# Will this change to a Trainium2 kernel pass its check?

The kernel runs 3 model parts in a row (gemma1b, dsv2, olmo1) on the 8 cores of one Trainium2 chip. It is written with Tile and Bass and kept as a source tree under src/, which a build step joins into one file. The check builds it, runs it in the instruction-level simulator with the race detector on, and compares the outputs with a reference. The source before the change passes.

## The change

~~~diff
--- a/src/dsv2/inputs.py
+++ b/src/dsv2/inputs.py
@@ -15,18 +15,20 @@
 def load_tiles(k, name, k0, k1, after=()):
     out = {"w_q": "d_wq_raw", "w_lift": "d_lift", "w_o": "d_wo"}[name]
     k.m.setdefault(("loaded", out), []).append(k.stream.load(k.sb[out][:, k0:k1, :], tiles(k.ins[f"dsv2_{name}"], k0, k1), after))
-def load_up(k, name, *starts, after=()):
+def load_up(k, name, *starts, after=(), ahead=None):
     for k0 in starts:
         out = k.sb[f"d_{name}"][:, FF * k0 : FF * (k0 + 4)].rearrange("p (c m n) -> p c m n", m=2, n=FF)
-        k.m.setdefault(f"d_{name}", []).append(k.stream.load(out, row_pairs(k.ins[f"dsv2_w_{name}"], k0 // 2, k0 // 2 + 2), after))
+        src, step = row_pairs(k.ins[f"dsv2_w_{name}"], k0 // 2, k0 // 2 + 2), 1 if ahead else 2
+        pairs = [(out[:, c : c + step], src[:, c : c + step]) for c in range(0, 2, step)]
+        k.m.setdefault(f"d_{name}", []).append(k.stream.pieces(pairs, after, ahead=ahead))
 def zero_down(k):
     for rows in (slice(32, 64), slice(64, 128)):
         k.pool.wait(k.pool.last)
         k.m["d_down zeros"] = k.pool.done(k.nc.gpsimd.memset(k.sb["d_down"][rows, 5, :], 0.0))
-def load_down(k, after):
+def load_down(k, after=()):
     for j in range(6):
         rows = 128 if j < 5 else HIDDEN[5][1]
         src = k.ins["dsv2_w_down"][128 * j : 128 * j + rows, :]
         ready = [after, k.m["folded"], k.m["d_down zeros"], k.m["d_prob", 1, 1] if j == 4 else None]
-        k.m.setdefault("d_down", []).append(k.stream.load(k.sb["d_down"][0:rows, j, :], src, ready, run=1024))
+        k.m.setdefault(("d_down", j // 3), []).append(k.stream.load(k.sb["d_down"][0:rows, j, :], src, ready, run=1024, ahead=3))
 
--- a/src/dsv2/mlp.py
+++ b/src/dsv2/mlp.py
@@ -38,9 +38,9 @@
 def down(k, g, n, bank, parts=(0, 1)):
     sb, (i, quad) = k.sb, divmod(n, 2)
     y = k.banks.acc(bank, 128, 512).rearrange("p (s c) -> p s c", s=4)
-    k.pe.wait(k.m["d_down"], k.banks.free[bank] if parts[0] == 0 else None)
+    k.pe.wait(k.banks.free[bank] if parts[0] == 0 else None)
     for part in parts:
-        k.pe.wait(k.m["d_hid", g, part])
+        k.pe.wait(k.m["d_down", part], k.m["d_hid", g, part])
         for j in range(3 * part, 3 * part + 3):
             w = sb["d_down"][:, j, :].rearrange("p (s i c) -> p i s c", s=8, i=2)[:, i, 4 * quad : 4 * quad + 4, :]
             t = mm(k, y, sb[f"d_hid{g}"][:, j, :], w, j == 0, j == 5, mark=j == 3 * part + 2)
--- a/src/dsv2/plan.py
+++ b/src/dsv2/plan.py
@@ -29,6 +29,6 @@
     row("D", 1024, ("d_a", [128, FF + PAD], BF))
     row("D", 3584, ("y1_tok", [128, 2, 256], BF), *((f"d_hid{g}", [128, 6, EACH], BF) for g in range(GROUPS)), ("x2b", [128, 2, 256], BF))
     row("D", 7680, ("y1f", [48, 256], BF))
-    for name, place_ in (("src0", 12800), ("src1", 17408), ("dst0", 8704), ("dst1", 32768)):
+    for name, place_ in (("src0", 27136), ("src1", 17408), ("dst0", 8704), ("dst1", 32768)):
         row("D", place_, (f"d_y_{name}", [128, 8, 2, EACH], BF))
 
--- a/src/olmo1/plan.py
+++ b/src/olmo1/plan.py
@@ -9,10 +9,10 @@
     row("D", 36864, ("o_v1", [128, 16, 128], BF))
     row("D", 21504, ("o_v2", [128, 16, 128], BF))
     row("D", 50368, ("o_wo", [128, 16, 256], BF))
-    at = row("D", 27168, ("o_e", [96, 128], F32), ("o_qk", [128, 4, 48], BF),
+    at = row("D", 13312, ("o_e", [96, 128], F32), ("o_qk", [128, 4, 48], BF),
              ("o_vT", [128, 96], F32), ("o_q", [128, 96], BF), ("o_qxk", [128, 96], F32))
-    assert at <= 31232
+    assert at <= 15360
     row("D", 8704, ("o_pb", [96, 1024], BF), ("o_pT", [128, 8, 96], BF))
-    row("D", 25632, ("o_cg", [128, 16, 48], BF))
+    row("D", 15360, ("o_cg", [128, 16, 48], BF))
     row("D", 31232, ("o_s", [128, 96], F32))
 
--- a/src/phases/dsv2.py
+++ b/src/phases/dsv2.py
@@ -11,11 +11,10 @@
     if sent == "kvT":
         inputs.load_tiles(k, "w_o", 0, 16, k.m["kvT", 0].ready)
         inputs.load_up(k, "gate", 8, 12)
-    elif sent == "d_mix":
-        inputs.load_up(k, "up", 0, after=[k.m["d_mix", 0].read, k.m["w parts", 1].read])
+        inputs.load_up(k, "up", 0, 4, after=k.m["w parts", 1].read, ahead=2)
     else:
-        inputs.load_up(k, "up", 4, 8, 12, after=k.m["xg", 0].read)
-        inputs.load_down(k, k.m["d_mix", 1].read)
+        inputs.load_up(k, "up", 8, 12, after=k.m["xg", 0].read)
+        inputs.load_down(k)
 def projections(k, g, banks):
     project.rotary(k, g, banks[0])
     for part, bank in zip((2, 0), banks[1:]):
@@ -58,7 +57,6 @@
     project.query(k, 1, 1, banks[3])
     for h in (0, 1):
         attend.mix(k, 0, h, h)
-    stream_behind(k, "d_mix")
     take_projections(k, 1, banks, (7, 2))
     for g in (0, 1):
         finish.spread_rows(k, g)
@@ -86,10 +84,9 @@
         attend.turn_probs(k, 1, h, bank)
     for h, bank in ((0, 6), (1, 7)):
         attend.mix(k, 1, h, bank)
-    stream_behind(k, "mixes")
+    stream_behind(k, "xg")
     act_tables.use(k, "exp tanh")
     g_mlp.down_part(k, 2, 1, 1, True)
-    out.seed(k, 1, 4)
     g_mlp.down_part(k, 2, 2, 5, False)
     finish.turn_all_rows(k, 0, (6, 7))
     finish.turn_all_rows(k, 1, (6, 7))
--- a/src/phases/last.py
+++ b/src/phases/last.py
@@ -10,17 +10,14 @@
     mlp.up(k, 0, 0, 1)
     mlp.hidden(k, 0, 0)
     for n in range(3):
-        inputs.load_keys(k, n, k.m["up done", 2])
+        inputs.load_keys(k, n, k.m["up done", 2], 5)
+    project.prepare(k)
     mlp.up(k, 0, 1, 0)
     mlp.turn_hidden(k, 0, 0, True)
-    out.w_o(k, 1, 4)
-    out.take(k, 1, 4)
-    mlp.up(k, 0, 1, 1, 0, 4)
-    out.send(k, 1, 4, 5)
-    mlp.up(k, 0, 1, 1, 4)
+    mlp.up(k, 0, 1, 1)
     mlp.hidden(k, 0, 1)
-    stream_for_olmo1(k)
     banks = (6, 7, 4, 5)
+    out.seed(k, 1, 0)
     for n in (0, 1):
         mlp.down(k, 0, n, banks[n], (0,))
     mlp.turn_hidden(k, 0, 1, False)
@@ -29,60 +26,66 @@
     for n in range(4):
         mlp.down(k, 0, n, banks[n], (1,))
     mlp.send_first(k)
-    finish.start(k, 2, 6)
-    finish.late_scale(k, 7)
+    out.w_o(k, 1, 0)
+    stream_for_olmo1(k)
+    out.take(k, 1, 0)
+    turn_keys(k, (6,), 0, on_act=True)
+    out.send(k, 1, 0, 3)
 def stream_for_olmo1(k):
     for i in range(3):
-        inputs.load_projection(k, i, [k.m["rows", "y0_0"], k.m["rows", "y0_1"], k.m["down 1", 2], k.m["seeded", 1]])
+        inputs.load_projection(k, i, [k.m["rows", "y0_0"], k.m["rows", "y0_1"], k.m["down 1", 2], k.m["seeded", 1]], 5)
     for part in (0, 1):
-        inputs.load_values(k, part, [k.m["query", 1, 1], k.m["kn", 1, 1], k.m["d_v", 1]])
+        inputs.load_values(k, part, [k.m["query", 1, 1], k.m["kn", 1, 1], k.m["d_v", 1]], 5)
     for part in (2, 3):
-        inputs.load_values(k, part, k.m["d_out", 1])
+        inputs.load_values(k, part, k.m["d_out", 1], 5)
 def second_group(k):
-    project.prepare(k)
+    turn_keys(k, (7, 4, 5, 6), 1, 2, 3, 4)
+    finish.start(k, 2, 1)
+    turn_keys(k, (7, 4), 5, 6)
+    finish.late_scale(k, 2)
+    mlp.first_rows(k, 5, 6)
+    project.send(k)
+    turn_keys(k, (7, 4), 7, 8)
+    finish.late_end(k, 2)
+    turn_keys(k, (5, 6, 7), 9, 10, 11)
     out.scales(k, 1)
+    finish.turn_rows(k, 2, (4, 5))
+    for part in (4, 5):
+        inputs.load_values(k, part, [k.m["y0 read"], k.m["y", 2].read], 5)
     mlp.up(k, 1, 0, 0)
-    finish.late_end(k, 5)
-    finish.turn_rows(k, 2, (6, 7))
-    for part in (4, 5):
-        inputs.load_values(k, part, [k.m["y0 read"], k.m["y", 2].read])
     mlp.up(k, 1, 0, 1)
     mlp.hidden(k, 1, 0)
-    mlp.first_rows(k, 7, 6)
-    project.send(k)
+    mlp.rows(k, 0, 6)
+def olmo1(k):
+    project.center(k, 4)
     mlp.up(k, 1, 1, 0)
+    project.token_scales(k, 4)
     mlp.turn_hidden(k, 1, 0, True)
+    project.project(k, 5)
+    project.spread_scales(k, 4)
     mlp.up(k, 1, 1, 1)
     mlp.hidden(k, 1, 1)
     inputs.load_wo(k, [k.m["d_up", 1, 1, 1], k.m["d_mix", 1].read])
-    turn_keys(k, (4, 5), 0, 1)
-    mlp.turn_hidden(k, 1, 1, True)
-    turn_keys(k, (6, 7, 4, 5), 2, 3, 4, 5, 6, 7, 8)
-    mlp.rows(k, 0, 6)
-def olmo1(k):
-    project.center(k, 4)
-    turn_keys(k, (7, 5), 9, 10, on_act=True)
-    project.token_scales(k, 4)
-    mlp.down(k, 1, 0, 0)
-    project.project(k, 5)
-    project.spread_scales(k, 4)
-    mlp.down(k, 1, 1, 1)
     project.rotate(k, 4, 5)
-    turn_keys(k, (7,), 11)
-    mlp.down(k, 1, 2, 2)
+    mlp.down(k, 1, 0, 6, (0,))
+    mlp.down(k, 1, 1, 7, (0,))
     for name in ("y0_0", "y0_1", "y0_2"):
         k.finished.output(k.sp, name)
     attend.scores(k, 0, 96, 4)
-    attend.turn_scores(k, 4, 5, 6)
-    attend.softmax(k, 5, 6)
-    mlp.down(k, 1, 3, 3)
-    attend.turn_probs(k, (5, 7), 6)
+    mlp.turn_hidden(k, 1, 1, True)
+    attend.turn_scores(k, 4, 5, 2)
+    attend.softmax(k, 5, 2)
+    for n, bank in ((0, 6), (1, 7)):
+        mlp.down(k, 1, n, bank, (1,))
+    attend.turn_probs(k, (5, 3), 2)
+    mlp.down(k, 1, 2, 6)
     attend.mix(k, 0, 4)
     attend.mix(k, 1, 4)
-    mlp.rows(k, 1, 6, (0,))
-    warm(k, 3, 4)
+    mlp.down(k, 1, 3, 7)
+    mlp.rows(k, 1, 0, (0,))
+    warm(k, 3, 1)
     o_out.w_o(k, 4)
-    mlp.rows(k, 1, 7, (1,))
+    mlp.rows(k, 1, 0, (1,))
 def dsv2_mlp_and_olmo1(k):
     first_group(k)
     second_group(k)
~~~

## Review

Which files make up src/, so that the placement, stream and wait code that the change touches can be located?

~~~text
$ wc -l src/*
     1 src/NAME
   206 src/build.py
     3 src/common/act_tables.py
    41 src/common/arena.py
    10 src/common/banks.py
   114 src/common/consts.py
    28 src/common/exchange.py
    19 src/common/finished.py
    35 src/common/kit.py
    29 src/common/lanes.py
    38 src/common/norms.py
    28 src/common/ops.py
    32 src/common/softmax.py
    24 src/common/stream.py
     7 src/common/warm.py
    35 src/dsv2/attend.py
     8 src/dsv2/config.py
    47 src/dsv2/fold.py
    31 src/dsv2/inputs.py
    37 src/dsv2/lift.py
    86 src/dsv2/mlp.py
    46 src/dsv2/out.py
    33 src/dsv2/plan.py
    57 src/dsv2/project.py
    40 src/gemma1b/attend.py
    10 src/gemma1b/config.py
    63 src/gemma1b/finish.py
    67 src/gemma1b/inputs.py
    61 src/gemma1b/mlp.py
    95 src/gemma1b/out.py
    33 src/gemma1b/plan.py
    65 src/gemma1b/qkv.py
    20 src/gemma1b/tables.py
    73 src/gemma1b/turn_x.py
    37 src/main.py
    73 src/olmo1/attend.py
     5 src/olmo1/config.py
    15 src/olmo1/inputs.py
    11 src/olmo1/keys.py
    11 src/olmo1/out.py
    17 src/olmo1/plan.py
    58 src/olmo1/project.py
   124 src/phases/attention.py
    99 src/phases/dsv2.py
     4 src/phases/keys.py
    90 src/phases/last.py
    72 src/phases/mlp.py
    12 src/schedule.py
  2150 total
~~~

The listing gave src/dsv2/plan.py 33 lines, and the change moves d_y_src0 there from 12800 to 27136. Which tiles and offsets does row D hold for dsv2?

~~~text
$ cat -n src/dsv2/plan.py | sed -n '1,33p'
1	from src.common.kit import BF, F32
2	from src.dsv2.config import EACH, FF, GROUPS, PAD
3	def place(k):
4	    row = k.sb.row
5	    row("C", 0, ("pair_gains", [9, 256], BF))
6	    row("C", 0, ("d_wq", [128, 9, 384], BF), ("d_wkv", [128, 9, 192], BF), ("d_lift", [128, 4, 512], BF), ("d_wo", [128, 16, 256], BF),
7	        ("d_down", [128, 6, 2048], BF))
8	    at = row("C", 24704, ("d_wq_raw", [128, 16, 384], BF), ("d_wkv_raw", [128, 16, 192], BF))
9	    assert at <= k.sb.at["d_down"] + 5 * 4096
10	    row("A", 0, ("d_gate", [128, 16 * FF], BF), ("d_up", [128, 16 * FF], BF))
11	    at = row("D", 43712, *((f"yr{h}", [128, 8, 11, 16], BF) for h in (0, 1)),
12	             *((f"kvT{h}", [128, 512], BF) for h in (0, 1)), *((f"kv_src{h}", [128, 64], BF) for h in (0, 1)),
13	             *((f"k_raw{h}", [128, 128], BF) for h in (0, 1)))
14	    at = row("D", at, ("qn", [128, 2, 256], BF), ("q_raw", [128, 256], BF), ("q_rot", [128, 256], BF), ("d_t1", [128, 128], F32),
15	        ("d_t2", [128, 128], F32), ("d_cosT", [128, 256], BF), ("d_sinT", [128, 256], BF), ("d_mix_src", [128, 2, 128], BF),
16	        ("k_rot", [128, 256], BF), ("kn", [128, 2, 256], BF), ("fold", [128, 384], F32))
17	    assert k.sb.at["fold"] == 58304 and at <= 60096
18	    row("D", 56768, ("fold2", [128, 384], F32))
19	    row("D", 60096, ("x2", [128, 2, 256], F32))
20	    row("D", 0, ("lat_sq0", [128, 4, 128], BF), ("lat_r0", [128, 128], F32), ("d_prob0", [128, 2, 128], F32), ("d_probn0", [128, 2, 128], BF),
21	        ("d_probT0", [128, 2, 128], BF), ("d_v", [128, 2, 256], BF), ("d_mix0", [128, 8, 2, 128], BF))
22	    row("D", 8704, ("lat_sq1", [128, 4, 128], BF), ("lat_r1", [128, 128], F32), ("d_probn1", [128, 2, 256], BF), ("d_probT1", [128, 2, 256], BF))
23	    row("D", 13312, ("d_mix1", [128, 8, 2, 128], BF))
24	    row("D", 49344, ("xg1", [128, 8, 258], BF))
25	    row("C", 41088, ("d_prob1", [128, 2, 256], F32))
26	    row("D", 27136, ("xg0", [128, 8, 258], BF), ("xg_src", [128, 2, 258], BF))
27	    row("D", 2560, ("x2_sq", [128, 2, 256], BF))
28	    row("D", 42176, ("d_th", [128, 384], F32))
29	    row("D", 1024, ("d_a", [128, FF + PAD], BF))
30	    row("D", 3584, ("y1_tok", [128, 2, 256], BF), *((f"d_hid{g}", [128, 6, EACH], BF) for g in range(GROUPS)), ("x2b", [128, 2, 256], BF))
31	    row("D", 7680, ("y1f", [48, 256], BF))
32	    for name, place_ in (("src0", 12800), ("src1", 17408), ("dst0", 8704), ("dst1", 32768)):
33	        row("D", place_, (f"d_y_{name}", [128, 8, 2, EACH], BF))
~~~

The listing gave src/phases/last.py 90 lines, which the change reorders heavily. What is the old order of calls there?

~~~text
$ cat -n src/phases/last.py | sed -n '1,80p'
1	from src.common.warm import warm
2	from src.dsv2 import mlp, out
3	from src.gemma1b import finish
4	from src.olmo1 import attend, inputs, project
5	from src.olmo1 import out as o_out
6	from src.phases.keys import turn_keys
7	def first_group(k):
8	    out.scales(k, 0)
9	    mlp.up(k, 0, 0, 0)
10	    mlp.up(k, 0, 0, 1)
11	    mlp.hidden(k, 0, 0)
12	    for n in range(3):
13	        inputs.load_keys(k, n, k.m["up done", 2])
14	    mlp.up(k, 0, 1, 0)
15	    mlp.turn_hidden(k, 0, 0, True)
16	    out.w_o(k, 1, 4)
17	    out.take(k, 1, 4)
18	    mlp.up(k, 0, 1, 1, 0, 4)
19	    out.send(k, 1, 4, 5)
20	    mlp.up(k, 0, 1, 1, 4)
21	    mlp.hidden(k, 0, 1)
22	    stream_for_olmo1(k)
23	    banks = (6, 7, 4, 5)
24	    for n in (0, 1):
25	        mlp.down(k, 0, n, banks[n], (0,))
26	    mlp.turn_hidden(k, 0, 1, False)
27	    for n in (2, 3):
28	        mlp.down(k, 0, n, banks[n], (0,))
29	    for n in range(4):
30	        mlp.down(k, 0, n, banks[n], (1,))
31	    mlp.send_first(k)
32	    finish.start(k, 2, 6)
33	    finish.late_scale(k, 7)
34	def stream_for_olmo1(k):
35	    for i in range(3):
36	        inputs.load_projection(k, i, [k.m["rows", "y0_0"], k.m["rows", "y0_1"], k.m["down 1", 2], k.m["seeded", 1]])
37	    for part in (0, 1):
38	        inputs.load_values(k, part, [k.m["query", 1, 1], k.m["kn", 1, 1], k.m["d_v", 1]])
39	    for part in (2, 3):
40	        inputs.load_values(k, part, k.m["d_out", 1])
41	def second_group(k):
42	    project.prepare(k)
43	    out.scales(k, 1)
44	    mlp.up(k, 1, 0, 0)
45	    finish.late_end(k, 5)
46	    finish.turn_rows(k, 2, (6, 7))
47	    for part in (4, 5):
48	        inputs.load_values(k, part, [k.m["y0 read"], k.m["y", 2].read])
49	    mlp.up(k, 1, 0, 1)
50	    mlp.hidden(k, 1, 0)
51	    mlp.first_rows(k, 7, 6)
52	    project.send(k)
53	    mlp.up(k, 1, 1, 0)
54	    mlp.turn_hidden(k, 1, 0, True)
55	    mlp.up(k, 1, 1, 1)
56	    mlp.hidden(k, 1, 1)
57	    inputs.load_wo(k, [k.m["d_up", 1, 1, 1], k.m["d_mix", 1].read])
58	    turn_keys(k, (4, 5), 0, 1)
59	    mlp.turn_hidden(k, 1, 1, True)
60	    turn_keys(k, (6, 7, 4, 5), 2, 3, 4, 5, 6, 7, 8)
61	    mlp.rows(k, 0, 6)
62	def olmo1(k):
63	    project.center(k, 4)
64	    turn_keys(k, (7, 5), 9, 10, on_act=True)
65	    project.token_scales(k, 4)
66	    mlp.down(k, 1, 0, 0)
67	    project.project(k, 5)
68	    project.spread_scales(k, 4)
69	    mlp.down(k, 1, 1, 1)
70	    project.rotate(k, 4, 5)
71	    turn_keys(k, (7,), 11)
72	    mlp.down(k, 1, 2, 2)
73	    for name in ("y0_0", "y0_1", "y0_2"):
74	        k.finished.output(k.sp, name)
75	    attend.scores(k, 0, 96, 4)
76	    attend.turn_scores(k, 4, 5, 6)
77	    attend.softmax(k, 5, 6)
78	    mlp.down(k, 1, 3, 3)
79	    attend.turn_probs(k, (5, 7), 6)
80	    attend.mix(k, 0, 4)
~~~

o_cg moves to D 15360 and o_e to D 13312, both over d_mix1, which spans D 13312 to 17408; d_y_src0 moves to D 27136, over xg0. Hazards named: these overlaps and the lost d_mix waits of up and down loads. What does olmo1 prepare write now that it runs before w_o of group 1?

~~~text
$ cat -n src/olmo1/project.py | sed -n '1,58p'
1	from src.common.kit import ALU, BF, F32, X
2	from src.common.norms import column_sums, over_tiles, over_tokens, pooled_end, pooled_start, squares
3	from src.common.ops import copy, mm, stt, ts, tt
4	def prepare(k):
5	    sb, dve = k.sb, k.dve
6	    temp = sb.tiny("o_rot_t", [128, 128], F32)
7	    dve.wait(k.m["tables"], k.m["gains"])
8	    a = ts(dve, temp[:], k.c["ident"], k.g["cos"], ALU.mult)
9	    dve.wait(a)
10	    k.m["o_rot"] = stt(dve, sb.tiny("o_rot", [128, 128], BF)[:], k.c["swap128"], k.g["sin"], temp[:], ALU.mult, ALU.add)
11	    mask = sb.tiny("o_mask", [96, 8], F32)
12	    by_slot = k.c["ident"][0:96, 0:96].rearrange("p (h m j) -> p j h m", h=2, j=4)
13	    k.m["o_mask"] = dve.done(k.nc.vector.tensor_reduce(out=mask[:].rearrange("p (j h) -> p j h", h=2), in_=by_slot, axis=X, op=ALU.add))
14	    k.pool.wait(k.pool.last)
15	    k.m["ones_f"] = k.pool.done(k.nc.gpsimd.memset(sb.tiny("ones_f", [128, 1], F32)[:], 1.0))
16	def send(k):
17	    k.m["y1T"] = k.exchange.gather(k.sb["y1T"][:].rearrange("p r m t -> p r (m t)"), k.sb["y1_first"][:].rearrange("p m t -> p (m t)"), "R p f -> S p R f",
18	                                     after=[k.m["y1 first"]])
19	def center(k, bank):
20	    sb, y = k.sb, k.sb["y1T"][:].rearrange("p r m t -> p (r m) t")
21	    mean, t = column_sums(k, bank, [y[:, j, :] for j in range(16)], sb["over2048"][:], [k.m["y1T"], k.m["over2048"]])
22	    k.dve.wait(k.m["y1T"], t)
23	    k.m["o_cg"], k.m["o_sq"] = [], []
24	    for i in (slice(0, 8), slice(8, 16)):
25	        c = k.banks.free[bank] = tt(k.dve, sb["o_c"][:, i, :], y[:, i, :], over_tiles(mean, 8), ALU.subtract)
26	        k.dve.wait(c)
27	        k.m["o_cg"].append(tt(k.dve, sb["o_cg"][:, i, :], sb["o_c"][:, i, :], over_tokens(k.g["o_a"][:, i], 48), ALU.mult))
28	        k.m["o_sq"].append(squares(k, sb["o_c"][:, i, :], c, sb["o_sq"][:, i, :]))
29	def project(k, bank):
30	    out = k.banks.acc(bank, 128, 288).rearrange("p (t b) -> p t b", t=6)
31	    k.pe.wait(k.banks.free[bank], k.m["eps"])
32	    mm(k, k.banks.acc(bank, 128, 288), k.sb["ones"][:], k.sb["zero"][:].to_broadcast([128, 288]), True, False)
33	    for piece in (0, 1):
34	        k.pe.wait(k.m["o_cg"][piece], [k.m["o_w", i][2 * piece : 2 * piece + 2] for i in range(3)])
35	        for part in range(6):
36	            for j in range(8 * piece, 8 * piece + 8):
37	                t = mm(k, out[:, part, :], k.sb["o_w"][:, part // 2, j, 128 * (part % 2) : 128 * (part % 2) + 128], k.sb["o_cg"][:, j, :],
38	                       False, part == 5 and j == 15, mark=j == 15)
39	    k.m["o_qkv"] = t
40	def token_scales(k, bank):
41	    k.m["o_total"] = pooled_start(k, k.sb["o_sq"][:], k.m["o_sq"], k.sb.tiny("o_total", [48, 1], F32)[:], 2048, bank)
42	def spread_scales(k, bank):
43	    scale, t = pooled_end(k, k.sb["o_total"][:], k.m["o_total"], bank)
44	    k.dve.wait(t)
45	    k.m["o_scale"] = k.banks.free[bank] = copy(k.dve, k.sb.tiny("o_scale", [128, 48], F32)[:], scale)
46	def rotate(k, bank, qkv_bank):
47	    sb, dve = k.sb, k.dve
48	    qkv = k.banks.acc(qkv_bank, 128, 288).rearrange("p (t b) -> p t b", t=6)
49	    dve.wait(k.m["o_qkv"], k.m["o_scale"])
50	    a = tt(dve, sb["o_qk"][:], qkv[:, 0:4, :], over_tiles(sb["o_scale"][:], 4), ALU.mult)
51	    k.m["o_vT"] = k.banks.free[qkv_bank] = tt(dve, sb["o_vT"][:].rearrange("p (h b) -> p h b", h=2), qkv[:, 4:6, :], over_tiles(sb["o_scale"][:], 2), ALU.mult)
52	    k.pe.wait(a, k.m["o_rot"], k.banks.free[bank])
53	    rot = k.banks.acc(bank, 128, 192)
54	    t = mm(k, rot, sb["o_rot"][:], sb["o_qk"][:].rearrange("p a b -> p (a b)"), True, True, mark=True)
55	    dve.wait(t)
56	    k.m["o_q"] = copy(dve, sb["o_q"][:], rot[:, 0:96])
57	    dve.wait(k.m["o_q"])
58	    k.m["o_qxk"] = k.banks.free[bank] = tt(dve, sb["o_qxk"][:], sb["o_q"][:], rot[:, 96:192], ALU.mult)
~~~

prepare writes tiny tiles o_rot_t, o_rot, o_mask and ones_f, none in row D, on DVE and pool. o_cg is written on DVE after a PE mark of column_sums. Which gemma1b tiles does row D place?

~~~text
$ cat -n src/gemma1b/plan.py | sed -n '1,33p'
1	from src.common.kit import BF, F32
2	from src.gemma1b.config import EACH, FF, GROUPS, KT, OWN, PAD
3	BLOCK = 8704
4	def place(k):
5	    row = k.sb.row
6	    row("A", 0, ("x_tok", [128, 3, 1152], BF), ("xT", [128, 9, 384], BF), ("w_k", [128, 9, 256], BF), ("w_v", [128, 9, 256], BF),
7	        ("w_q", [128, 9, 256], BF), ("w_o", [128, 2, 1152], BF),
8	        *((f"w_{way}{a}", [128 - 64 * a, 1152], BF) for way in ("src", "dst") for a in (0, 1)))
9	    row("B", 0, ("w_gate", [128, KT * FF + PAD], BF), ("w_up", [128, KT * FF + PAD], BF), ("w_down", [128, 7, 1152], BF))
10	    row("B", 24576, *((f"y0_side{g}", [128, KT, 128], BF) for g in (0, 1)))
11	    row("D", 43712, ("y0_rows0", [128, 1152], BF))
12	    row("D", 58560, ("y0_rows1", [128, 768], BF))
13	    row("D", 59840, ("pairs", [128, 64], BF), ("pairs8", [64, 32], BF))
14	    k.sb.tiny("y0_rows2", [128, 384], BF)
15	    row("C", 22656, ("junk", [128, 3, 1152], BF), ("x48", [48, 1152], BF))
16	    at = row("D", 0, ("mask", [128, 2, 384], BF), ("cos", [128, 3, 128], BF), ("sin", [128, 3, 128], BF), ("head_gains", [1, 512], BF),
17	             ("ck", [128, 3, 256], F32), ("sk", [128, 3, 256], F32), ("cq", [128, 2, 256], F32), ("sq", [128, 2, 256], F32),
18	             ("kT", [128, 2, 384], BF), ("qT", [128, 2, 192], BF), ("v", [128, 3, 256], BF), ("t1", [128, 2, 256], F32),
19	             ("t2", [128, 2, 256], F32), ("kr", [128, 3, 256], BF), ("prob", [128, 2, 384], F32), ("probn", [128, 2, 384], BF),
20	             ("probT", [128, 3, 192], BF))
21	    at = row("D", at, ("mixT", [128, 2, 192], BF), ("cos_q", [128, 2, 128], BF), ("sin_q", [128, 2, 128], BF))
22	    assert at <= 32768
23	    at = row("D", 32768, ("xo", [128, KT, OWN], BF), ("x1", [128, KT, OWN], F32), ("nsq", [128, KT, OWN], BF), ("yg", [128, KT, OWN], F32))
24	    for g in range(GROUPS):
25	        at = row("D", at, (f"h_src{g}", [128, KT, EACH], BF), (f"yr_src{g}", [128, KT + 2, EACH], BF))
26	    at = row("D", at, ("y0_tok", [16, 1152], BF))
27	    assert at <= 43712
28	    for g in range(GROUPS):
29	        row("D", BLOCK * g + 4096, (f"y_src{g}", [128, 1152], BF), (f"y_dst{g}", [128, 1152], BF))
30	    row("D", BLOCK * 2, ("hT2", [128, 8, KT, EACH], BF), ("hid2", [128, 7, 128], BF), ("gate2", [128, 7, 128], BF))
31	    at = row("D", 43712, *((f"hT{g}", [128, 8, KT, EACH], BF) for g in (0, 1)), *((f"hid{g}", [128, 7, 128], BF) for g in (0, 1)),
32	             ("act1", [128, 2, 128], BF))
33	    assert at <= 58304
~~~

gemma1b row D places xo, x1, nsq, yg, h_src, yr_src and y0_tok from 32768 on. Row C holds d_down from 22656, over d_prob1 at 41088, and load_down no longer waits for the mix of group 1. What marks d_prob?

~~~text
$ cat -n src/dsv2/attend.py | sed -n '1,35p'
1	from src.common.ops import act_copy, copy, mm, turn
2	from src.common.softmax import row_exps, row_probs
3	from src.dsv2.config import SCALE
4	def scores(k, g, h, bank):
5	    sb, rot, keys, q = k.sb, slice(64 * h, 64 * h + 64), 128 * (g + 1), slice(128 * g, 128 * g + 128)
6	    k.pe.wait([(k.m["kn", i, h], k.m["k_rot", i]) for i in range(g + 1)], k.m["query", g, h], k.m["q_rot", g], k.banks.free[bank])
7	    s = k.banks.acc(bank, 128, keys)
8	    mm(k, s, sb["qn"][:, h, q], sb["kn"][:, h, 0:keys], True, False)
9	    mm(k, s, sb["q_rot"][rot, q], sb["k_rot"][rot, 0:keys], False, False)
10	    t = mm(k, s[:, keys - 128 : keys], k.c["ident"], k.c["tri"], False, True, mark=True)
11	    k.m["d_scores", g, h] = (s, t, sb[f"d_prob{g}"][:, h, :], sb[f"d_probn{g}"][:, h, :])
12	def _parts(k, g):
13	    return [k.m["d_scores", g, 0], k.m["d_scores", g, 1]]
14	def exps(k, g, banks):
15	    k.m["d_exps", g] = row_exps(k, f"d{g}", _parts(k, g), SCALE)
16	    for h in (0, 1):
17	        k.banks.free[banks[h]] = k.m["d_exps", g][h]
18	def probs(k, g):
19	    k.m["d_prob", g, 0], k.m["d_prob", g, 1] = row_probs(k, f"d{g}", _parts(k, g), k.m["d_exps", g])
20	def turn_probs(k, g, h, bank):
21	    sb = k.sb
22	    k.pe.wait(k.m["d_prob", g, h], k.banks.free[bank])
23	    for b in range(g + 1):
24	        t = turn(k, k.banks.turn(bank, 128, 128, 128 * b), sb[f"d_probn{g}"][:, h, 128 * b : 128 * b + 128], k.c["ident"], mark=b == g)
25	    k.dve.wait(t)
26	    k.m["d_probT", g, h] = k.banks.free[bank] = copy(k.dve, sb[f"d_probT{g}"][:, h, :], k.banks.turn(bank, 128, 128 * (g + 1)))
27	def mix(k, g, h, bank):
28	    sb, out = k.sb, k.banks.acc(bank, 128, 128)
29	    k.pe.wait(k.m["d_probT", g, h], [k.m["d_v", i] for i in range(g + 1)], k.banks.free[bank])
30	    for b in range(g + 1):
31	        t = mm(k, out, sb["d_v"][:, b, 128 * h : 128 * h + 128], sb[f"d_probT{g}"][:, h, 128 * b : 128 * b + 128], b == 0, b == g, mark=b == g)
32	    k.act.wait(t, k.m["d_mix", 0].read if g else None)
33	    e = k.banks.free[bank] = act_copy(k, sb["d_mix_src"][:, h, :], out)
34	    if h:
35	        k.m["d_mix", g] = k.exchange.gather(sb[f"d_mix{g}"][:], sb["d_mix_src"][:], "R p h t -> S p R h t", after=[e])
~~~

d_prob 1 is the mark of row_probs and the old load_down also waited for d_mix 1 read; mix of group 1 waits for d_mix 0 read on ACT before it overwrites d_mix_src. What do read and ready of a gather mean, and which semaphores and counts does the exchange use?

~~~text
$ cat -n src/common/exchange.py | sed -n '1,28p'
1	from concourse import mybir
2	from src.common.lanes import Mark
3	F32 = mybir.dt.float32
4	class Exchange:
5	    def __init__(self, k):
6	        self.k, self.sends = k, 0
7	        self.all_read = []
8	    def _send(self, after, out, in_, **word):
9	        pool = self.k.pool
10	        pool.wait(after)
11	        n, self.sends = self.sends, self.sends + 1
12	        arrived, read = self.k.tc.alloc_semaphore(f"arrived{n}"), self.k.tc.alloc_semaphore(f"read{n}")
13	        trigger = pool.eng.remote_dma_broadcast_einops(out, in_, remote_sem=arrived, local_sem=read, **word)
14	        mark = Mark(arrived, trigger.ins.remote_sem_inc())
15	        mark.read = Mark(read, pool.eng.remote_dma_broadcast_local_sem_inc)
16	        mark.ready = after
17	        self.all_read.append(mark.read)
18	        return mark
19	    def prime(self):
20	        sb = self.k.sb
21	        if "prime_src" not in sb.tensors:
22	            self.k.m["prime_src"] = self.k.pool.done(self.k.nc.gpsimd.memset(sb.tiny("prime_src", [128, 2], F32)[:], 0.0))
23	        landing = sb.tiny(f"prime{self.sends}", [128, 8, 2], F32)
24	        self.all_read.append(self.gather(landing[:], sb["prime_src"][:], "R p c -> S p R c", after=[self.k.m["prime_src"]]))
25	    def gather(self, out, in_, word=None, after=()):
26	        return self._send(after, out, in_, repeat=word or "R p f -> S R p f")
27	    def scatter(self, out, in_, word, after=()):
28	        return self._send(after, out, in_, rearrange=word)
~~~

A gather or scatter carries one arrived and one read semaphore of its own, so counts are per send. New hazard: the change sends y1T before late_end of group 2, while dst1 at D 32768 lies over xo, x1, nsq and yg. What do late_end and its parts read there?

~~~text
$ cat -n src/gemma1b/finish.py | sed -n '1,63p'
1	from src.common.kit import ALU, F32, I32
2	from src.common.norms import over_tiles, pooled_end, pooled_start, squares, token_scale
3	from src.common.ops import act_copy, copy, tt, turn
4	from src.gemma1b.config import D, EACH, KT
5	from src.gemma1b.mlp import total
6	from src.gemma1b.out import norm_end, norm_room, norm_start, own
7	def start(k, g, bank):
8	    y, ready = total(k, g, bank)
9	    k.banks.free[bank] = norm_start(k, g, y, ready, k.g["g_m2"])
10	def y0_of(k, g):
11	    return k.sb[f"yr_src{g}"][:, 0:9, :]
12	def end(k, g, bank):
13	    sb, y = k.sb, y0_of(k, g)
14	    a = norm_end(k, g, bank)
15	    k.dve.wait(a)
16	    sq, yg = norm_room(k, g)
17	    k.m["y0b", g] = tt(k.dve, y, yg, sb["x1"][:, :, own(g)], ALU.add)
18	    k.m["y0 sq", g] = squares(k, y, k.m["y0b", g], sq)
19	def late_scale(k, bank):
20	    k.m["late scale"] = pooled_start(k, norm_room(k, 2)[0], k.m["norm sq", 2], k.sb["n_total"][:], D, bank)
21	def late_end(k, bank):
22	    sb, yg = k.sb, norm_room(k, 2)[1]
23	    scale, t = pooled_end(k, sb["n_total"][:], k.m["late scale"], bank)
24	    k.dve.wait(k.m["norm gained", 2], t)
25	    a = k.banks.free[bank] = tt(k.dve, yg, yg, over_tiles(scale, KT), ALU.mult)
26	    k.dve.wait(a)
27	    k.m["y0b", 2] = tt(k.dve, y0_of(k, 2), yg, sb["x1"][:, :, own(2)], ALU.add)
28	def scale(k, g, bank):
29	    sb, src = k.sb, k.sb[f"yr_src{g}"]
30	    ones = [sb["twos"][:] if kt < 7 else sb["ones"][:] for kt in range(KT)]
31	    ready = [k.m["y0 sq", g], k.m["twos"]]
32	    scale = src.bitcast(F32)[:].rearrange("p a b -> p (a b)")[:, 72:88]
33	    k.m["y0 scale", g] = token_scale(k, norm_room(k, g)[0], ready, scale, 2048, bank, ones)
34	def send(k, g):
35	    sb, src = k.sb, k.sb[f"yr_src{g}"]
36	    k.m["yr", g] = k.exchange.gather(sb[f"yr{g}"].bitcast(I32)[:].rearrange("p r a b -> p r (a b)"), src.bitcast(I32)[:].rearrange("p a b -> p (a b)"),
37	                                      "R p f -> S p R f", after=[k.m["y0 scale", g], k.m["y0b", g]])
38	def _turn(k, n, src, outs, banks):
39	    done = []
40	    for b, k0, k1, out in ((banks[0], 0, 6, outs[0]), (banks[1], 6, 9, outs[1])):
41	        k.pe.wait(k.banks.free[b])
42	        for kt in range(k0, k1):
43	            t = turn(k, k.banks.turn(b, n, 128, 128 * (kt - k0)), src[:, kt, :], k.c["ident"], mark=kt == k1 - 1)
44	        k.act.wait(t)
45	        e = k.banks.free[b] = act_copy(k, out, k.banks.turn(b, n, 128 * (k1 - k0)))
46	        done.append(e)
47	    return done
48	def spread_rows(k, g):
49	    k.pool.wait(k.m["yr", g], k.m["up done", 2], k.pool.last)
50	    out = k.sb[f"y0_side{g}"][:].rearrange("p k (r t) -> p r k t", r=8)
51	    k.m["y0 side", g] = copy(k.pool, out, k.sb[f"yr{g}"][:, :, 0:9, :])
52	def turn_all_rows(k, g, banks):
53	    sb = k.sb
54	    k.pe.wait(k.m["y0 side", g])
55	    k.act.wait(k.m["y0 side", g], k.m["k_rot", 1], k.m["q_rot", 1])
56	    outs = (sb["y0_rows1"][:], sb["y0_rows2"][:]) if g else (sb["y0_rows0"][:, 0:768], sb["y0_rows0"][:, 768:1152])
57	    k.m["rows", f"y0_{g}"] = _turn(k, 128, sb[f"y0_side{g}"], outs, banks)
58	def turn_rows(k, g, banks):
59	    sb = k.sb
60	    k.pe.wait(k.m["y0b", g])
61	    done = _turn(k, EACH, y0_of(k, g), (sb["y0_tok"][:, 0:768], sb["y0_tok"][:, 768:1152]), banks)
62	    k.m["rows", "y0_2"] = k.exchange.gather(k.rows["y0_2"][:, :, :], sb["y0_tok"][:], after=done)
63	    k.m["y0 read"] = k.m["rows", "y0_2"].read
~~~

The same hazard has a second side in the d_y sends. When is d_y_dst1 sent, on which engine and behind which marks, and where are the d_y sources written?

~~~text
$ cat -n src/dsv2/mlp.py | sed -n '1,80p'
1	import concourse.bass as bass
2	from src.common.kit import ACT, ALU
3	from src.common.ops import act_copy, activate, copy, mm, stt, tt, turn
4	from src.dsv2.config import FF, PAD, PARTS
5	BANKS = ((0, 2), (1, 3))
6	FIRST = 48
7	def pad_hidden(k):
8	    k.pool.wait(k.m["d_prob", 0, 0], k.m["d_prob", 0, 1])
9	    k.m["d_zeros"] = k.pool.done(k.nc.gpsimd.memset(k.sb["d_a"][:, FF : FF + PAD], 0.0))
10	def up(k, g, part, which, k0=0, k1=16):
11	    sb, w, bank, (h0, n) = k.sb, ("d_gate", "d_up")[which], BANKS[part][which], PARTS[part]
12	    k.pe.wait(k.m[w][0], k.m["xg", g], k.banks.free[bank] if k0 == 0 else None)
13	    for kt in range(k0, k1):
14	        k.pe.wait(k.m[w][kt // 4])
15	        t = mm(k, k.banks.acc(bank, 128, n), sb[f"xg{g}"][:, kt // 2, 128 * (kt % 2) : 128 * (kt % 2) + 128],
16	               sb[w][:, FF * kt + h0 : FF * kt + h0 + n], kt == 0, kt == 15, mark=kt == k1 - 1)
17	    k.m["d_up", g, part, which] = t
18	def hidden(k, g, part):
19	    sb, (gate, up_), (h0, n) = k.sb, BANKS[part], PARTS[part]
20	    a, th = sb["d_a"][:, h0 : h0 + n], sb["d_th"][:, 0:n]
21	    k.act.wait(k.m["d_up", g, part, 0], k.m["x2_half", g], k.m.get("d_th free"))
22	    t = activate(k, th, k.banks.acc(gate, 128, n), ACT.Tanh, scale=sb[f"x2_half{g}"][:])
23	    k.dve.wait(t, k.m["turned", 0, part] if g else None)
24	    s = k.banks.free[gate] = k.m["d_th free"] = stt(k.dve, a, th, 1.0, k.banks.acc(gate, 128, n), ALU.add, ALU.mult)
25	    k.dve.wait(s, k.m["d_up", g, part, 1], k.m["x2_square", g])
26	    k.m["d_hid rows", g, part] = k.banks.free[up_] = stt(k.dve, a, k.banks.acc(up_, 128, n), sb[f"x2_square{g}"][:], a, ALU.mult, ALU.mult)
27	def turn_hidden(k, g, part, on_act):
28	    sb, bank = k.sb, BANKS[part][0]
29	    k.pe.wait(k.m["d_hid rows", g, part], k.m["d_zeros"], k.banks.free[bank])
30	    for j in range(3):
31	        at = 128 * (3 * part + j)
32	        t = turn(k, k.banks.turn(bank, 128, 128, 128 * j), sb["d_a"][:, at : at + 128], k.c["ident"], mark=j == 2)
33	    k.m["turned", g, part] = t
34	    out, src = sb[f"d_hid{g}"][:, 3 * part : 3 * part + 3, :], k.banks.turn(bank, 128, 384).rearrange("p (j t) -> p j t", j=3)
35	    lane = k.act if on_act else k.dve
36	    lane.wait(t)
37	    k.m["d_hid", g, part] = k.banks.free[bank] = act_copy(k, out, src) if on_act else copy(k.dve, out, src)
38	def down(k, g, n, bank, parts=(0, 1)):
39	    sb, (i, quad) = k.sb, divmod(n, 2)
40	    y = k.banks.acc(bank, 128, 512).rearrange("p (s c) -> p s c", s=4)
41	    k.pe.wait(k.m["d_down"], k.banks.free[bank] if parts[0] == 0 else None)
42	    for part in parts:
43	        k.pe.wait(k.m["d_hid", g, part])
44	        for j in range(3 * part, 3 * part + 3):
45	            w = sb["d_down"][:, j, :].rearrange("p (s i c) -> p i s c", s=8, i=2)[:, i, 4 * quad : 4 * quad + 4, :]
46	            t = mm(k, y, sb[f"d_hid{g}"][:, j, :], w, j == 0, j == 5, mark=j == 3 * part + 2)
47	    if parts[-1] == 0:
48	        return
49	    src, dst = sb[f"d_y_src{g}"], sb[f"d_y_dst{g}"]
50	    lane, out = (k.dve, k.act)[n % 2], src[:, 4 * quad : 4 * quad + 4, i, :]
51	    lane.wait(t)
52	    e = k.banks.free[bank] = act_copy(k, out, y) if n % 2 else copy(k.dve, out, y)
53	    k.m["d_y part", g, n] = e
54	    if g and quad:
55	        after = [k.m["d_y part", g, n - 1], e, k.m["y1T"]]
56	        k.m["d_y", g, i] = [k.exchange.scatter(dst[:, :, i, :], src[:, :, i, :], "R p S c -> S p R c", after=after)]
57	def send_first(k):
58	    src, dst, word = k.sb["d_y_src0"], k.sb["d_y_dst0"], "R p S i c -> S p R i c"
59	    after = [*(k.m["d_y part", 0, n] for n in range(4)), k.m["d_mix", 1]]
60	    sends = [k.exchange.scatter(dst[rows], src[rows], word, after=after) for rows in (slice(0, FIRST), slice(FIRST, 128))]
61	    k.m["d_y first"], k.m["d_y", 0, 0], k.m["d_y", 0, 1] = sends[0], sends, sends
62	def _sums(k, g, bank, tokens, tiles):
63	    count = tiles[-1] + 1 - tiles[0]
64	    y = k.banks.acc(bank, tokens, 128 * count)
65	    for r in range(8):
66	        t = mm(k, y, k.c["ident"][0:tokens, 0:tokens], k.sb[f"d_y_dst{g}"][0:tokens, r, tiles[0] : tiles[-1] + 1, :], r == 0, r == 7, mark=r == 7)
67	    return y, t
68	def first_rows(k, bank, turn_bank):
69	    sb = k.sb
70	    k.pe.wait(k.m["d_y first"], k.banks.free[bank])
71	    y, t = _sums(k, 0, bank, FIRST, (0, 1))
72	    k.dve.wait(t, k.m["x2", 0])
73	    a = k.banks.free[bank] = tt(k.dve, sb["y1f"][:], y, sb["x2"][0:FIRST, 0, :], ALU.add)
74	    k.pe.wait(a, k.banks.free[turn_bank])
75	    for m in (0, 1):
76	        t = turn(k, k.banks.turn(turn_bank, 128, FIRST, FIRST * m), sb["y1f"][:, bass.ds(m, 128, step=2)], k.c["ident"][0:FIRST, 0:FIRST], mark=m == 1)
77	    k.dve.wait(t)
78	    k.m["y1 first"] = k.banks.free[turn_bank] = copy(k.dve, sb["y1_first"][:], k.banks.turn(turn_bank, 128, 2 * FIRST).rearrange("p (m t) -> p m t", m=2))
79	def rows(k, g, bank, tiles=(0, 1)):
80	    sb, cols = k.sb, slice(128 * tiles[0], 128 * tiles[-1] + 128)
~~~

The d_y_dst1 scatter of each group-1 half waits for y1T (src/dsv2/mlp.py lines 55 and 56), and late_end reads x1 and yg on DVE (src/gemma1b/finish.py lines 21 to 27). Which tiles does norm_room return for group 2, and who else uses x1, yg and dst1?

~~~text
$ grep -rnE 'norm_room|"x1"|"yg"|"nsq"|"xo"|d_y_dst|def own|"y1T"|"y1 first"' src
src/olmo1/project.py:17:    k.m["y1T"] = k.exchange.gather(k.sb["y1T"][:].rearrange("p r m t -> p r (m t)"), k.sb["y1_first"][:].rearrange("p m t -> p (m t)"), "R p f -> S p R f",
src/olmo1/project.py:18:                                     after=[k.m["y1 first"]])
src/olmo1/project.py:20:    sb, y = k.sb, k.sb["y1T"][:].rearrange("p r m t -> p (r m) t")
src/olmo1/project.py:21:    mean, t = column_sums(k, bank, [y[:, j, :] for j in range(16)], sb["over2048"][:], [k.m["y1T"], k.m["over2048"]])
src/olmo1/project.py:22:    k.dve.wait(k.m["y1T"], t)
src/olmo1/plan.py:7:    row("A", 44160, ("y1T", [128, 8, 2, 48], BF))
src/gemma1b/turn_x.py:58:def own_ew(k, i, bank):
src/gemma1b/turn_x.py:68:def own_x(k, bank):
src/gemma1b/turn_x.py:73:    k.m["xo"] = k.banks.free[bank] = copy(k.dve, k.sb["xo"][:], k.banks.turn(bank, 128, 432).rearrange("p (k t) -> p k t", k=KT))
src/gemma1b/plan.py:23:    at = row("D", 32768, ("xo", [128, KT, OWN], BF), ("x1", [128, KT, OWN], F32), ("nsq", [128, KT, OWN], BF), ("yg", [128, KT, OWN], F32))
src/gemma1b/finish.py:6:from src.gemma1b.out import norm_end, norm_room, norm_start, own
src/gemma1b/finish.py:16:    sq, yg = norm_room(k, g)
src/gemma1b/finish.py:17:    k.m["y0b", g] = tt(k.dve, y, yg, sb["x1"][:, :, own(g)], ALU.add)
src/gemma1b/finish.py:20:    k.m["late scale"] = pooled_start(k, norm_room(k, 2)[0], k.m["norm sq", 2], k.sb["n_total"][:], D, bank)
src/gemma1b/finish.py:22:    sb, yg = k.sb, norm_room(k, 2)[1]
src/gemma1b/finish.py:27:    k.m["y0b", 2] = tt(k.dve, y0_of(k, 2), yg, sb["x1"][:, :, own(2)], ALU.add)
src/gemma1b/finish.py:33:    k.m["y0 scale", g] = token_scale(k, norm_room(k, g)[0], ready, scale, 2048, bank, ones)
src/gemma1b/out.py:27:def own(g):
src/gemma1b/out.py:29:def norm_room(k, g):
src/gemma1b/out.py:30:    return k.sb["nsq"][:, :, own(g)], k.sb["yg"][:, :, own(g)]
src/gemma1b/out.py:32:    sq, yg = norm_room(k, g)
src/gemma1b/out.py:38:    (sq, yg), scale = norm_room(k, g), k.sb["n_scale"][:, own(g)]
src/gemma1b/out.py:48:    sq = [squares(k, y[:, i], k.m["y_attn", a], _natural(sb["nsq"][:, :, cols], count)[:, i]) for i in range(count)]
src/gemma1b/out.py:52:        out = _natural(sb["yg"][:, :, cols], count)[:, i]
src/gemma1b/out.py:58:    k.m["scale1"] = token_scale(k, k.sb["nsq"][:, :, cols], sq, scale, D, bank)
src/gemma1b/out.py:60:    sb, t, (_, yg) = k.sb, own(g), norm_room(k, g)
src/gemma1b/out.py:63:    k.dve.wait(a, k.m["xo"])
src/gemma1b/out.py:64:    b = k.m["x1", g] = tt(k.dve, sb["x1"][:, :, t], yg, sb["xo"][:, :, t], ALU.add)
src/gemma1b/out.py:66:    k.m["x1 gained", g] = tt(k.dve, yg, sb["x1"][:, :, t], over_tokens(k.g["g_m"], EACH), ALU.mult)
src/gemma1b/out.py:69:    k.m["x1 sq", g] = squares(k, k.sb["x1"][:, :, own(g)], k.m["x1", g], norm_room(k, g)[0])
src/gemma1b/out.py:72:    k.m["h", g] = tt(k.dve, k.sb[f"h_src{g}"][:], norm_room(k, g)[1], over_tiles(scale, KT), ALU.mult)
src/gemma1b/out.py:78:    _h(k, g, scale, token_scale(k, norm_room(k, g)[0], k.m["x1 sq", g], scale, D, bank))
src/gemma1b/out.py:85:        k.m["late scale"] = pooled_start(k, sb["nsq"][:, :, cols], sq, total, D, bank)
src/gemma1b/out.py:91:        k.m["late scale"] = pooled_start(k, norm_room(k, 2)[0], k.m["x1 sq", 2], sb["n_total"][:], D, bank)
src/phases/mlp.py:14:        d_inputs.load_tiles(k, "w_q", k0, k1, [k.m["head scale", "q", 1], k.m["xo"]])
src/phases/dsv2.py:8:    inputs.load_up(k, "gate", 0, after=[k.m["y", 1].ready, k.m["x1", 2], k.m["y_attn", 1]])
src/dsv2/mlp.py:49:    src, dst = sb[f"d_y_src{g}"], sb[f"d_y_dst{g}"]
src/dsv2/mlp.py:55:        after = [k.m["d_y part", g, n - 1], e, k.m["y1T"]]
src/dsv2/mlp.py:58:    src, dst, word = k.sb["d_y_src0"], k.sb["d_y_dst0"], "R p S i c -> S p R i c"
src/dsv2/mlp.py:66:        t = mm(k, y, k.c["ident"][0:tokens, 0:tokens], k.sb[f"d_y_dst{g}"][0:tokens, r, tiles[0] : tiles[-1] + 1, :], r == 0, r == 7, mark=r == 7)
(41 lines in all)
~~~

norm_room(2) is nsq and yg, and x1 own 2 is read by late_end; no line shown orders a peer's dst1 write after that read. On the d_down side, load_down now waits for folded and d_down zeros, and at j 4 for d_prob 1 1 too. Which engines read d_prob for each head in row_probs?

~~~text
$ cat -n src/common/softmax.py | sed -n '1,32p'
1	from src.common.kit import ACT, ALU, F32
2	from src.common.ops import activate, rowmax, ts
3	def _column(k, name, i, s):
4	    return k.sb[name][0 : s.shape[0], i : i + 1]
5	def row_exps(k, name, parts, scale):
6	    for n in ("top", "sum"):
7	        k.sb.tiny(f"{name}_{n}", [128, len(parts)], F32)
8	    top, total = (lambda i, s: _column(k, f"{name}_top", i, s)), (lambda i, s: _column(k, f"{name}_sum", i, s))
9	    maxima = []
10	    for i, (s, ready, _, _) in enumerate(parts):
11	        k.dve.wait(ready)
12	        maxima.append(rowmax(k, top(i, s), s))
13	    for i, (s, _, _, _) in enumerate(parts):
14	        k.dve.wait(maxima[i])
15	        maxima[i] = ts(k.dve, top(i, s), top(i, s), -scale, ALU.mult)
16	    reads = []
17	    for i, (s, _, e, _) in enumerate(parts):
18	        k.act.wait(maxima[i])
19	        reads.append(activate(k, e, s, ACT.Exp, scale=scale, bias=top(i, s), accum=total(i, s)))
20	    return reads
21	def row_probs(k, name, parts, reads):
22	    done = []
23	    for i, (s, _, e, p) in enumerate(parts):
24	        k.dve.wait(reads[i])
25	        total = _column(k, f"{name}_sum", i, s)
26	        a = k.dve.done(k.nc.vector.reciprocal(total, total))
27	        k.dve.wait(a)
28	        done.append(ts(k.dve, p, e, total, ALU.mult))
29	    return done
30	def row_softmax(k, name, parts, scale):
31	    reads = row_exps(k, name, parts, scale)
32	    return row_probs(k, name, parts, reads), reads
~~~

row_probs reads both heads on DVE in order, so the mark of head 1 covers d_prob1 before d_down 4: closed. The dst1 hazard stays. Do the library's own comments on the race detector say how it orders accesses of several cores?

~~~text
$ grep -rnE '\b[Rr]ace( |_)(detect|check)|detect_race|RaceDetector|\b(data )?race between' lib/concourse
(library or docs, not printed)
~~~

The library lines list clocks of senders in race_detector.pyi, so cross-core order is likely checked. The dst1 overwrite of x1 and yg stays open and weighs most. Does the check report it?

## Verdict

1. The change moves d_y_src0, o_e and o_cg, delays group 1's output projection, and drops the d_mix waits of up and down loads. project.send now precedes late_end.
2. Placement: d_y_src0 (27136) follows the up matmuls that read xg0. Closed.
3. d_down: row_probs reads both heads on DVE, so d_prob 1 1 covers d_prob1. Closed.
4. d_y_dst1 starts at D 32768, over xo, x1, nsq and part of yg. A peer scatters into it after y1T (mlp.py lines 55 and 56).
5. Before, late_end preceded first_rows on DVE, so y1T proved that each receiver had finished with x1 and yg.
6. Now y1T waits for y1 first alone, and late_end (finish.py lines 21 to 27) reads x1 and yg and writes yg later. No line read carries a later mark from the receiver to the sender: y0_2 rows are awaited on SP for the output only.
7. The detector has sender clocks, so it likely reports this as a data race.

Forecast: data race.

## The check

~~~text
tile_stack_gemma1b_dsv2_olmo1.py: 46 modules, 1993 lines
E   concourse.bass_interp.WorkerRaceCondition: Worker process crashed during simulation: 1 (exit code 1), 2 (exit code 1), 3 (exit code 1), 4 (exit code 1), 5 (exit code 1), 6 (exit code 1), 7 (exit code 1), 8 (exit code 1)
E   Worker 1 raised bass_rust.RaceCondition: Multi-core race on timed_kernel/d_y_dst1_219: prior op issued by core 0, current op issued by core 4 (detected on core 0)
E   WRITE(timed_kernel/d_y_dst1_219) without proper synchronization with prior op READ(timed_kernel/x1_137) which is core 0 DVE instruction #223, but this WRITE is only synchronized with core 0 DVE instructions through #220.
E   Prior Instruction I-2742 : DVE TensorTensor wait:S[lane_dve]>=222 out=[dt.bfloat16@timed_kernel/yr_src2_145_set:[[176, 128], [1, 144]]] in=[dt.float32@timed_kernel/yg_139_set+32:[[432, 128], [48, 9], [1, 16]], dt.float32@timed_kernel/x1_137_set+32:[[432, 128], [48, 9], [1, 16]]] op=AluOpType.add  update:S[lane_dve]++1 layer=timed_kernel
E   Current Instruction I-3252 :  PL RemoteDMABroadcastHostgenTriggerAnt wait:S[arrived19]>=16 out=[dt.bfloat16@timed_kernel/d_y_dst1_219_set:[[2048, 128], [256, 8], [1, 128]]] in=[dt.bfloat16@timed_kernel/d_y_src1_217_set:[[2048, 128], [256, 8], [1, 128]]] contiguous_bytes=256 remote_sem=183 remote_sem_name=arrived22 local_sem_update=SyncUpdate(sync_type='semaphore', id=184, ant_name='read22', update_mode='sem-add-imm', update_value=16, update_reg=None) src_stride_d=512 src_stride_i=262144 src_stride_j=0 dst_stride_s=512 dst_stride_i=262144 dst_stride_j=0 dim_i=128 dim_j=1 dst_shared=False cce=0 cce_dtype=0 replica_group_size=8 port_peer_only=False  layer=timed_kernel
E   Prior READ AP: PhysicalAccessPattern(ap=[[432, 128], [48, 9], [1, 16]], offset=32, dtype=dt.float32, dynamic_ap_info=None, memref='timed_kernel/x1_137', memsetref='timed_kernel/x1_137_set', shape_register=None, bass_ap=None)
E   Current WRITE AP: PhysicalAccessPattern(ap=[[2048, 128], [1, 128]], offset=1024, dtype=dt.bfloat16, dynamic_ap_info=None, memref='timed_kernel/d_y_dst1_219', memsetref='timed_kernel/d_y_dst1_219_set', shape_register=None, bass_ap=None)
E   Shadow view of prior READ:828
E   Shadow view of current WRITE:2365
E   Prior Instruction Traceback:
E     File "test_sim_stack_gemma1b_dsv2_olmo1.py", line 1161, in test_tile_stack_gemma1b_dsv2_olmo1
E       _rtest()
E     File "test_sim_stack_gemma1b_dsv2_olmo1.py", line 867, in test_tile_stack_gemma1b_dsv2_olmo1
E       _ret = tile_stack_gemma1b_dsv2_olmo1_kernel(tc, ins, outs)
E     File "src/main.py:26, in tile_stack_gemma1b_dsv2_olmo1_kernel
E       schedule__run(k)
E     File "src/schedule.py:7, in schedule__run
E       phases_last__dsv2_mlp_and_olmo1(k)
E     File "src/phases/last.py:91, in phases_last__dsv2_mlp_and_olmo1
E       phases_last__second_group(k)
E     File "src/phases/last.py:49, in phases_last__second_group
E       gemma1b_finish__late_end(k, 2)
E     File "src/gemma1b/finish.py:27, in gemma1b_finish__late_end
E       k.m["y0b", 2] = common_ops__tt(k.dve, gemma1b_finish__y0_of(k, 2), yg, sb["x1"][:, :, gemma1b_out__own(2)], common_kit__ALU.add)
E     File "src/common/ops.py:14, in common_ops__tt
E       return lane.done(lane.eng.tensor_tensor(out=out, in0=a, in1=b, op=op))
E   Current Instruction Traceback:
E     File "test_sim_stack_gemma1b_dsv2_olmo1.py", line 1161, in test_tile_stack_gemma1b_dsv2_olmo1
E       _rtest()
E     File "test_sim_stack_gemma1b_dsv2_olmo1.py", line 867, in test_tile_stack_gemma1b_dsv2_olmo1
E       _ret = tile_stack_gemma1b_dsv2_olmo1_kernel(tc, ins, outs)
E     File "src/main.py:26, in tile_stack_gemma1b_dsv2_olmo1_kernel
E       schedule__run(k)
E     File "src/schedule.py:7, in schedule__run
E       phases_last__dsv2_mlp_and_olmo1(k)
E     File "src/phases/last.py:92, in phases_last__dsv2_mlp_and_olmo1
E       phases_last__olmo1(k)
E     File "src/phases/last.py:79, in phases_last__olmo1
E       dsv2_mlp__down(k, 1, n, bank, (1,))
E     File "src/dsv2/mlp.py:56, in dsv2_mlp__down
...
E       trigger = pool.eng.remote_dma_broadcast_einops(out, in_, remote_sem=arrived, local_sem=read, **word)
E     File "concourse/bass.py", line 830, in remote_dma_broadcast_einops
E   (The other workers' errors are in this exception's `raised`, and on stderr.)
1 failed
~~~

## Finding the cause

The check answered yes: core 4 writes d_y_dst1 on core 0 while x1 is read by DVE instruction 223 there, ordered only through 220. The rows y0_2 gather follows late_end on each core. How does finished await that gather, and may another engine await it too?

~~~text
$ cat -n src/common/finished.py | sed -n '1,19p'
1	class Finished:
2	    def __init__(self, k):
3	        self.k, self.sem = k, k.tc.alloc_semaphore("finished")
4	        self.lanes = (k.pe, k.act, k.dve, k.pool, k.sp)
5	        self.landed = {}
6	    def output(self, lane, name):
7	        sem = self.landed[name] = self.k.tc.alloc_semaphore(f"landed_{name}")
8	        lane.wait(self.k.m["rows", name])
9	        lane.eng.nop().then_inc(sem, 1)
10	    def end(self):
11	        for lane in self.lanes:
12	            lane.eng.nop().then_inc(self.sem, 1)
13	    def done(self):
14	        k = self.k
15	        inside = {"y0_0": ["y0_rows0"], "y0_1": ["y0_rows1", "y0_rows2"]}
16	        names = {n: sorted(set().union(*map(k.sb.sharing, inside[n]))) for n in inside}
17	        rows = {n: [k.sb[s][:] for s in names[n]] if n in names else [k.rows[n][:]] for n in self.landed}
18	        rest = [k.sb[n][:] for n in sorted(k.sb.used.difference(*names.values()))] + [b[:] for b in k.banks.f32]
19	        return {(sem, 1): rows[n] for n, sem in self.landed.items()} | {(self.sem, len(self.lanes)): rest}
~~~

output awaits the arrived mark of rows y0_2 on a given lane and raises a separate landed semaphore, with no clear of the arrived one shown. Does src/main.py treat the rows semaphores in any other way, such as a clear at the end?

~~~text
$ cat -n src/main.py | sed -n '1,37p'
1	from src.common.kit import BF, Kit
2	from src.dsv2 import plan as dsv2_plan
3	from src.gemma1b import plan as gemma_plan
4	from src.olmo1 import plan as olmo1_plan
5	from src import schedule
6	ALL = ("core_a", "core_b", "hbm")
7	HEADS = ("core_a", "core_b")
8	def input_shard_spec():
9	    return {
10	        "gemma1b_w_q": (None, HEADS), "gemma1b_w_o": (HEADS, None), "gemma1b_w_gate": (None, ALL), "gemma1b_w_up": (None, ALL), "gemma1b_w_down": (ALL, None),
11	        "dsv2_w_q": (None, ALL), "dsv2_w_lift": (None, ALL), "dsv2_w_o": (None, ALL), "dsv2_g_m": (ALL,),
12	        "dsv2_w_gate": (None, ALL), "dsv2_w_up": (None, ALL), "dsv2_w_down": (ALL, None),
13	        "olmo1_w_q": (None, ALL), "olmo1_w_k": (None, ALL), "olmo1_w_v": (None, ALL), "olmo1_w_o": (None, ALL),
14	        "olmo1_k_past": (None, ALL, None, None), "olmo1_v_past": (None, ALL, None, None),
15	    }
16	def tile_stack_gemma1b_dsv2_olmo1_kernel(tc, ins, outs):
17	    nc = tc.nc
18	    k = Kit(tc, ins, outs)
19	    gemma_plan.place(k)
20	    dsv2_plan.place(k)
21	    olmo1_plan.place(k)
22	    shapes = {"y0_2": [8, 16, 1152], "y1_0": [128, 8, 256], "y1_1a": [128, 8, 128], "y1_1b": [128, 8, 128], "y2": [48, 8, 256]}
23	    rows = k.rows = {name: nc.dram_tensor(f"rows_{name}", shape, BF, addr_space="Shared") for name, shape in shapes.items()}
24	    done = {}
25	    with tc.tile_critical(name="all", done=done):
26	        schedule.run(k)
27	        done.update(k.finished.done())
28	    store = lambda out, in_: nc.sync.dma_start(out=out, in_=in_, cond=k.sp_pid == 0, max_dma_last_dim=2304)
29	    store(outs[0][0:128, :], k.sb["y0_rows0"][:])
30	    store(outs[0][128:256, 0:768], k.sb["y0_rows1"][:])
31	    store(outs[0][128:256, 768:1152], k.sb["y0_rows2"][:])
32	    store(outs[0][256:384, :], rows["y0_2"].rearrange("r i d -> (r i) d"))
33	    store(outs[1][0:128, :], rows["y1_0"].rearrange("p r c -> p (r c)"))
34	    halves = outs[1][128:256, :].rearrange("p (r i c) -> p i r c", r=8, i=2)
35	    store(halves[:, 0], rows["y1_1a"][:, :, :])
36	    store(outs[2][:, :], rows["y2"].rearrange("p r c -> p (r c)"))
37	    store(halves[:, 1], rows["y1_1b"][:, :, :])
~~~

src/main.py shows one critical section around the schedule and no clear of the rows marks there; the y0_2 rows are shared DRAM. The other cores' late_end is thus provable from arrived y0_2 rows. Does the check pass when the d_y scatters of group 1 also wait for those rows?

The message names a WRITE to d_y_dst1 on core 0 by the scatter issued by core 4 (src/dsv2/mlp.py line 56) and the READ of x1 by DVE instruction 223 on core 0, the add in late_end (src/gemma1b/finish.py line 27). d_y_dst1 starts at D 32768 and covers x1. The scatter waits for y1T, whose send waits for y1 first, so core 4 knows core 0's DVE only through 220. In the old order late_end stood before first_rows, so y1T covered it. The change put mlp.first_rows and project.send before finish.late_end in second_group of src/phases/last.py, so y1T left earlier and no mark that the scatter awaited covered late_end. The gather of rows y0_2 leaves after the turns, which wait for y0b 2, the mark of that add.

~~~diff
--- a/src/dsv2/mlp.py
+++ b/src/dsv2/mlp.py
@@ -52,7 +52,7 @@
     e = k.banks.free[bank] = act_copy(k, out, y) if n % 2 else copy(k.dve, out, y)
     k.m["d_y part", g, n] = e
     if g and quad:
-        after = [k.m["d_y part", g, n - 1], e, k.m["y1T"]]
+        after = [k.m["d_y part", g, n - 1], e, k.m["y1T"], k.m["rows", "y0_2"]]
         k.m["d_y", g, i] = [k.exchange.scatter(dst[:, :, i, :], src[:, :, i, :], "R p S c -> S p R c", after=after)]
 def send_first(k):
     src, dst, word = k.sb["d_y_src0"], k.sb["d_y_dst0"], "R p S i c -> S p R i c"
~~~

The check likely passes. Each core's y0_2 rows arrive after its late_end and turns, and pool now waits for all of them before the group 1 scatters. The y0_2 gather stands earlier on pool, so no cycle of waits is likely. The early y1T send is kept.

~~~text
tile_stack_gemma1b_dsv2_olmo1.py: 46 modules, 1993 lines
Relative error of output 0 in the simulator: 5.175e-03
Relative error of output 1 in the simulator: 6.796e-03
Relative error of output 2 in the simulator: 7.742e-03
1 passed
~~~

## Why

In second_group of src/phases/last.py the change puts mlp.first_rows and project.send ahead of finish.late_end. Tile d_y_dst1 covers x1. The group 1 scatter in src/dsv2/mlp.py waited for y1T, whose send waits for "y1 first", so y1T no longer showed that a receiver's late_end had read x1. The check raised RaceCondition: core 4's write to d_y_dst1 on core 0 against the x1 read by DVE instruction 223, ordered only through 220. With the arrival of rows y0_2 added to that scatter's waits, the check passed.

The peers' writes over x1 held where the scatter's waits named a gather sent after late_end (y1T before the change, rows y0_2 in the version that passed), and failed where y1T, sent before late_end, was the only gather named.

Read before the verdict: src/dsv2/plan.py:1-33, src/phases/last.py:1-80, src/olmo1/project.py:1-58, src/gemma1b/plan.py:1-33, src/dsv2/attend.py:1-35, src/common/exchange.py:1-28, src/gemma1b/finish.py:1-63, src/dsv2/mlp.py:1-80, src/common/softmax.py:1-32.
